# Will this change to a Trainium2 kernel pass its check?

The kernel runs 3 model parts in a row (switch, bloom560, glmedge) on the 8 cores of one Trainium2 chip. It is written with Tile and Bass and kept as a source tree under src/, which a build step joins into one file. The check builds it, runs it in the instruction-level simulator with the race detector on, and compares the outputs with a reference. The source before the change passes.

## The change

~~~diff
--- a/src/common/exchange.py
+++ b/src/common/exchange.py
@@ -2,32 +2,38 @@
 from concourse.replica_groups import get_cc_xor_peer_info
 from src.common.arena import BF
 from src.common.kernel import CORES
-def exchange(k, parts, **pattern):
-    sent = k.nc.gpsimd.remote_dma_broadcast_local_sem_inc * len(parts)
-    with k.tc.collective(replica_groups=CORES, shared_outs=[out for out, _ in parts], sems=len(parts) + 1) as cc:
+def exchange(k, parts, then=None, moves=(), **pattern):
+    n, sent = len(parts), k.nc.gpsimd.remote_dma_broadcast_local_sem_inc * len(parts)
+    outs = [out for out, _ in parts] + [every for _, every, _ in moves]
+    with k.tc.collective(replica_groups=CORES, shared_outs=outs, sems=n + 1 + len(moves)) as cc:
         for (out, in_), sem in zip(parts, cc.sems):
-            inc = cc.remote_dma_broadcast_einops(out, in_, remote_sem=sem, local_sem=cc.sems[-1], **pattern)
+            inc = cc.remote_dma_broadcast_einops(out, in_, remote_sem=sem, local_sem=cc.sems[n], **pattern)
             cc.wait_inc(sem, inc, acquire=[out])
-        cc.wait_inc(cc.sems[-1], sent, acquire_for_writing=[in_ for _, in_ in parts], block_collective=True)
+        cc.wait_inc(cc.sems[n], sent, acquire_for_writing=[in_ for _, in_ in parts], block_collective=True)
+        if then:
+            then()
+            send_to_rank0(k, cc, moves, cc.sems[n + 1 :])
 def on_rank0(k, work):
     for arm in k.tc.SwitchCoreId([mybir.EngineType.SP], n=128):
         if arm.logical % 8 == 0:
             work()
 def to_rank0(k, moves):
-    tc = k.tc
-    with tc.collective(replica_groups=CORES, shared_outs=[every for _, every, _ in moves], sems=len(moves), stream=moves[0][0].tensor.name) as cc:
-        for arm in tc.SwitchCoreId([mybir.EngineType.Pool], n=128):
-            rank = arm.logical % 8
-            if rank:
-                peer = get_cc_xor_peer_info(arm.logical, rank, node_id_4=arm.node_id_4)
-                route = dict(pid=peer.peer_pid, routing_id=peer.peer_routing_id, dma_engine_mask=peer.peer_dma_mask)
-                for (part, _, place), sem in zip(moves, cc.sems):
-                    cc.remote_dma(place(rank), part, remote_sem=sem, **route)
-                continue
+    with k.tc.collective(replica_groups=CORES, shared_outs=[every for _, every, _ in moves], sems=len(moves), stream=moves[0][0].tensor.name) as cc:
+        send_to_rank0(k, cc, moves, cc.sems, barrier=True)
+def send_to_rank0(k, cc, moves, sems, barrier=False):
+    for arm in k.tc.SwitchCoreId([mybir.EngineType.Pool], n=128):
+        rank = arm.logical % 8
+        if rank:
+            peer = get_cc_xor_peer_info(arm.logical, rank, node_id_4=arm.node_id_4)
+            route = dict(pid=peer.peer_pid, routing_id=peer.peer_routing_id, dma_engine_mask=peer.peer_dma_mask)
+            for (part, _, place), sem in zip(moves, sems):
+                cc.remote_dma(place(rank), part, remote_sem=sem, **route)
+            continue
+        if barrier:
             cc.wait_entry_barrier(synchronizes=[])
-            masks = [get_cc_xor_peer_info(arm.logical ^ r, r, node_id_4=arm.node_id_4).peer_dma_mask for r in range(1, 8)]
-            for (_, every, _), sem in zip(moves, cc.sems):
-                cc.wait_inc(sem, sum(mask.bit_count() for mask in masks), acquire=[every])
+        masks = [get_cc_xor_peer_info(arm.logical ^ r, r, node_id_4=arm.node_id_4).peer_dma_mask for r in range(1, 8)]
+        for (_, every, _), sem in zip(moves, sems):
+            cc.wait_inc(sem, sum(mask.bit_count() for mask in masks), acquire=[every])
 class Rows:
     def __init__(self, k, tile, out):
         self.k, self.tile = k, tile
@@ -47,9 +53,9 @@
     def own(self):
         for tile, _, cols in self.tiles:
             self.k.nc.scalar.dma_start(out=self.out[0:16, cols], in_=tile[0:16, :])
-    def send(self):
+    def moves(self):
         place = lambda every: lambda rank: every[16 * rank : 16 * rank + 16, :]
-        to_rank0(self.k, [(tile[0:16, :], every[:, :], place(every)) for tile, every, _ in self.tiles])
+        return [(tile[0:16, :], every[:, :], place(every)) for tile, every, _ in self.tiles]
     def store(self):
         for _, every, cols in self.tiles:
             self.k.nc.sync.dma_start(out=self.out[16:, cols], in_=every[16:, :])
--- a/src/common/stream.py
+++ b/src/common/stream.py
@@ -1,4 +1,4 @@
-RING = 16
+RING = 8
 class Stream:
     def __init__(self, tc):
         self.queue = tc.nc.sync
--- a/src/glmedge/front.py
+++ b/src/glmedge/front.py
@@ -17,17 +17,18 @@
     one = dve(v.tensor_copy(a.y1b[:, lo:mid], a.ps[:, lo:mid]))
     finished(k, dve, "y1b")
     dve.wait(v, one)
-    first = dve(mean_square(nc, v, a.junk3[:], a.y1b[:, lo:mid], R, a.r3[:, 0:1]))
+    dve.wait(v, dve(mean_square(nc, v, a.junk3[:], a.y1b[:, lo:mid], R, a.r3[:, 0:1])))
+    first = dve(v.tensor_scalar(a.r3[:, 0:1], a.r3[:, 0:1], EPS, None, op0=ALU.add))
     beside()
-    dve.wait(v, first)
     pe.wait(s, done[1])
-    act.wait(v, act(mean_square(nc, s, a.gate3[:, 0:512], a.ps[:, mid:hi], R, a.r3[:, 1:2])))
-    total = dve(v.tensor_scalar(a.r3[:, 0:1], a.r3[:, 0:1], a.r3[:, 1:2], EPS, op0=ALU.add, op1=ALU.add))
+    squared = act(mean_square(nc, s, a.gate3[:, 0:512], a.ps[:, mid:hi], R, a.r3[:, 1:2]))
+    act.wait(v, squared)
     two = dve(v.tensor_copy(a.y1b[:, mid:hi], a.ps[:, mid:hi]))
     finished(k, dve, "y1b")
-    dve.wait(s, total)
-    act.wait(s, act(s.activation(a.r3[:, 0:1], a.r3[:, 0:1], ACTF.Ln)))
-    rstd = act(s.activation(a.r3[:, 0:1], a.r3[:, 0:1], ACTF.Exp, scale=-0.5))
+    act.wait(s, squared)
+    dve.wait(s, first)
+    act.wait(s, act(s.activation(a.r3[:, 1:2], a.r3[:, 1:2], ACTF.Ln, bias=a.r3[:, 0:1])))
+    rstd = act(s.activation(a.r3[:, 0:1], a.r3[:, 1:2], ACTF.Exp, scale=-0.5))
     dve.wait(v, two)
     return rstd
 def scale(k, rstd):
--- a/src/schedule.py
+++ b/src/schedule.py
@@ -30,9 +30,7 @@
         y1.send()
         glm.feed(k)
         on_rank0(k, lambda: (y1.own(), y1.store()))
-        exchange(k, [(a.parts3_0[:], a.part3_0[:]), (a.parts3_1[:], a.part3_1[:])], rearrange="R (S j) f -> S (R j) f", sizes=dict(j=16))
-        glm.finish(k)
-        y2.own()
-        y2.send()
+        parts = [(a.parts3_0[:], a.part3_0[:]), (a.parts3_1[:], a.part3_1[:])]
+        exchange(k, parts, lambda: (glm.finish(k), y2.own()), y2.moves(), rearrange="R (S j) f -> S (R j) f", sizes=dict(j=16))
         on_rank0(k, y2.store)
 
--- a/src/switch/outproj.py
+++ b/src/switch/outproj.py
@@ -21,10 +21,13 @@
     for i, (lo, hi) in enumerate(WIDE):
         pe.wait(s, ticks[i])
         squared = act(mean_square(nc, s, a.junk_s[:, lo:hi], a.ps[:, lo:hi], D, a.rr[:, i : i + 1]))
-    act.wait(v, squared)
-    dve.wait(s, dve(v.tensor_scalar(a.rr[:, 0:1], a.rr[:, 0:1], a.rr[:, 1:2], EPS, op0=ALU.add, op1=ALU.add)))
-    act.wait(s, act(s.activation(a.rr[:, 0:1], a.rr[:, 0:1], ACTF.Ln)))
-    rstd = act(s.activation(a.rr[:, 0:1], a.rr[:, 0:1], ACTF.Exp, scale=-0.5))
+        if i == 0:
+            act.wait(v, squared)
+            first = dve(v.tensor_scalar(a.rr[:, 0:1], a.rr[:, 0:1], EPS, None, op0=ALU.add))
+    act.wait(s, squared)
+    dve.wait(s, first)
+    act.wait(s, act(s.activation(a.rr[:, 1:2], a.rr[:, 1:2], ACTF.Ln, bias=a.rr[:, 0:1])))
+    rstd = act(s.activation(a.rr[:, 0:1], a.rr[:, 1:2], ACTF.Exp, scale=-0.5))
     warm(k, 6, 6)
     act.wait(v, rstd)
     act.wait(s, rstd)
@@ -37,5 +40,4 @@
             rows = a.ps[:, 1024 * (h + 1) + lo : 1024 * (h + 1) + hi]
             pe.wait(eng, pe(nc.tensor.matmul(rows, a.sel[:, h, :], a.h1[:, lo:hi], start=True, stop=True)))
             c(copy(a.sent[:, h, lo:hi], rows))
-    warm(k, 6, 9)
 
--- a/src/switch/route.py
+++ b/src/switch/route.py
@@ -9,6 +9,7 @@
     st.load(a.gown, a.gown[:], src(g, k.pid_sp * 256, (2048, 4), (8, 32), (1, 8)))
 def masks(k):
     nc, a, v, dve, ps = k.nc, k.a, k.nc.vector, k.dve, k.a.bank(7)
+    warm(k, 6, 1)
     v.tensor_copy(a.gownf[:], a.gown[:])
     v.tensor_scalar(a.mall[:], a.gall[:], 0.0, None, op0=ALU.not_equal)
     dve.wait(v, dve(v.tensor_scalar(a.counti[:, 1:2], a.counti[:, 0:1], 2, 7, op0=ALU.logical_shift_right, op1=ALU.bitwise_and)))
@@ -18,7 +19,6 @@
     v.tensor_copy(a.mine[:, 0:1], a.sums[:, bass.ds(k.pid, 1)])
     dve.wait(v, dve(v.tensor_scalar(a.owner[:], a.count[:, 0:8].unsqueeze(2).broadcast_to([128, 8, 16]), a.core[:], None, op0=ALU.is_equal)))
     dve.wait(nc.tensor, dve(v.tensor_tensor(a.split[:], a.owner[:, :, 0:8], a.sums[:].unsqueeze(1).broadcast_to([128, 8, 8]), op=ALU.mult)))
-    warm(k, 6, 2)
     nc.tensor.matmul(ps[:, 0:8], a.below[:], a.mown[:], start=True, stop=True)
     nc.tensor.matmul(ps[:, 16:17], a.owner[:].rearrange("p d j -> p (d j)"), a.mine[:, 0:1], start=True, stop=True)
     k.pe.wait(v, k.pe(nc.tensor.matmul(ps[0:1, 64:128], a.ones[:, 0:1], a.split[:].rearrange("p r c -> p (r c)"), start=True, stop=True)))
--- a/src/switch/sections.py
+++ b/src/switch/sections.py
@@ -109,15 +109,16 @@
         outproj.begin(k)
         touch(k, pe="wo1", act="sent", dve="h1", bank=6, spare=5)
         warm(k, 6, 2)
-        ticks = outproj.project(k)
-        outproj.select(k, ticks)
+        constants.build_rows(k)
+        route.gated(k)
+        k.dve(k.nc.vector.tensor_copy(a.gm1f[:], a.gm1[:]))
+        ready = route.receiver(k)
+        outproj.select(k, outproj.project(k))
         finished(k, k.act, "sent")
         finished(k, k.dve, "sent")
         resume(k)
-        constants.build_rows(k)
-        route.gated(k)
-        k.dve(k.nc.vector.tensor_copy(a.gm1f[:], a.gm1[:]))
-        route.turn(k, route.receiver(k))
+        route.turn(k, ready)
+        warm(k, 6, 8)
 def expert(k):
     nc, a = k.nc, k.a
     with section(
~~~

## Review

The diff changes the exchange collective, the stream ring, two rstd computations, and the order of set-up work in dispatch in sections.py. This read asks how schedule.py orders the sections and the collectives around them.

~~~text
$ cat -n src/schedule.py | sed -n '1,60p'
1	from src.bloom560 import sections as bloom
2	from src.common.exchange import Blocks, Rows, exchange, on_rank0
3	from src.glmedge import sections as glm
4	from src.switch import sections as switch
5	from src.switch.fallback import fallback, read_flag
6	HEADS, ROWS = "R p S t -> S p R t", "R (S j) a f -> S (R j) a f"
7	def run(k):
8	    a = k.a
9	    y0, y1 = Rows(k, a.y0b, k.outs[0]), Rows(k, a.y1b, k.outs[1])
10	    y2 = Blocks(k, [(a.y2_0, a.y2all_0, slice(0, 1024)), (a.y2_1, a.y2all_1, slice(1024, 2048))], k.outs[2])
11	    with k.tc.manual_schedule():
12	        switch.attend(k)
13	        exchange(k, [(a.got1[:], a.mix1[:])], rearrange=HEADS)
14	        switch.dispatch(k)
15	        exchange(k, [(a.sent_in[:], a.sent[:])], rearrange=ROWS, sizes=dict(j=16))
16	        flag = read_flag(k)
17	        switch.expert(k)
18	        exchange(k, [(a.back_in[:], a.back[:])], rearrange=ROWS, sizes=dict(j=16))
19	        fallback(k, flag)
20	        bloom.begin(k)
21	        halves = enumerate((a.zall2_0, a.zall2_1))
22	        exchange(k, [(out[:].rearrange("p r k t -> p r (k t)"), a.z2t[:, c, :, :].rearrange("p k t -> p (k t)")) for c, out in halves], repeat="R p f -> S p R f")
23	        bloom.attend(k)
24	        y0.own()
25	        exchange(k, [(a.got2[:], a.mix2[:])], rearrange=HEADS)
26	        y0.send()
27	        bloom.feed(k)
28	        on_rank0(k, y0.store)
29	        exchange(k, [(a.x4n[:], a.z4[1:32:2, :])], repeat="R j f -> S (R j) f")
30	        y1.send()
31	        glm.feed(k)
32	        on_rank0(k, lambda: (y1.own(), y1.store()))
33	        exchange(k, [(a.parts3_0[:], a.part3_0[:]), (a.parts3_1[:], a.part3_1[:])], rearrange="R (S j) f -> S (R j) f", sizes=dict(j=16))
34	        glm.finish(k)
35	        y2.own()
36	        y2.send()
37	        on_rank0(k, y2.store)
~~~

The change moves set-up work in sections.py. This read asks how dispatch and expert run, including the lines the change moves.

~~~text
$ cat -n src/switch/sections.py | sed -n '80,159p'
80	        keys[0][0].wait(nc.tensor, keys[0][1])
81	        qkv.project_v(k, 0, x, range(2))
82	        second_k = qkv.project(k, qkv.K, 1, x)
83	        queries = qkv.queries(k, 0, first_q, on_act=True)
84	        k.dve.wait(nc.vector, sides)
85	        own = qkv.own(k, 0, queries)
86	        first_v = qkv.project_v(k, 0, x, range(2, 4))
87	        keys.append(qkv.keys(k, 1, second_k, on_act=True))
88	        first_v = qkv.values(k, 0, first_v, ones)
89	        for ticket in got_b:
90	            nc.vector.wait_ge(*ticket)
91	        k.pool.wait(nc.vector, zeros)
92	        k.pool.wait(nc.scalar, zeros)
93	        k.pool.wait(nc.tensor, late)
94	        attention.Attention(k, x, ones, {0: [*keys, (k.dve, own)], 1: [(k.act, first_v)]}).run()
95	def dispatch(k):
96	    a = k.a
97	    with section(
98	        k, "switch_dispatch",
99	        pe="ps ident selg compact xo got1 wo1 sel h1 zeros below mown owner mine ones split blocks nrowb",
100	        act="ps zeros junk_s rr h1",
101	        dve="ps gown gownf mown rank sel pos16 selg gall mall sums mine core owner split nrow nrowb cnt ncmax row16 same16 counti gm1 gm1f val compact count comb expand h1 rr",
102	    ):
103	        rest(k, "mix1")
104	        bloom_load.load_up(k, (1,))
105	        bloom_load.load_out_projection(k, (0,))
106	        route.masks(k)
107	        route.sender(k)
108	        finished(k, k.dve, "flag")
109	        outproj.begin(k)
110	        touch(k, pe="wo1", act="sent", dve="h1", bank=6, spare=5)
111	        warm(k, 6, 2)
112	        ticks = outproj.project(k)
113	        outproj.select(k, ticks)
114	        finished(k, k.act, "sent")
115	        finished(k, k.dve, "sent")
116	        resume(k)
117	        constants.build_rows(k)
118	        route.gated(k)
119	        k.dve(k.nc.vector.tensor_copy(a.gm1f[:], a.gm1[:]))
120	        route.turn(k, route.receiver(k))
121	def expert(k):
122	    nc, a = k.nc, k.a
123	    with section(
124	        k, "switch_experts",
125	        pe="ps sent_in compact hc w_e_gate w_e_up hid1 w_e_down expand eo zeros",
126	        act="ps zeros gm1f hc relu1 eo back wraw2 ga2f wqkv2",
127	        dve="ps gm1f hc relu1 hid1 eo back alibi2 slope2 ga2 gx2 gm2 bm2 ga2f gx2f gm2f bm2f wqkv2 wext2",
128	        pool="hid1 alibi2",
129	    ):
130	        touch(k, pe="compact", act="hc relu1", dve="hid1")
131	        warm(k, 5, 5)
132	        tail = k.pool(nc.gpsimd.memset(a.hid1[:, :, experts.SLOTS :], 0.0))
133	        got_down = load.load_expert(k, "down")
134	        bloom_load.load_out_projection(k, (1,))
135	        bloom_load.load_up(k, (3, 4, 5, 6))
136	        ready = experts.compaction(k)
137	        aside = prepare.alongside(k)
138	        hid = experts.gate_up(k, ready, aside)
139	        for _ in aside:
140	            pass
141	        experts.expand(k, hid, experts.down(k, hid, tail, got_down))
~~~

The moved lines call route.gated and route.receiver. This read asks which tiles, banks and waits those functions use.

~~~text
$ cat -n src/switch/route.py | sed -n '1,80p'
1	import concourse.bass as bass
2	from src.common.arena import BF
3	from src.common.kernel import ALU, AX, src
4	from src.common.warm import warm
5	from src.switch.config import SLOTS, WINDOW
6	def load_gates(k):
7	    g, st, a = k.ins["switch_gates"], k.stream, k.a
8	    st.load(a.gall, a.gall[:], g[:, :].rearrange("(p i) c -> p i c", i=8))
9	    st.load(a.gown, a.gown[:], src(g, k.pid_sp * 256, (2048, 4), (8, 32), (1, 8)))
10	def masks(k):
11	    nc, a, v, dve, ps = k.nc, k.a, k.nc.vector, k.dve, k.a.bank(7)
12	    v.tensor_copy(a.gownf[:], a.gown[:])
13	    v.tensor_scalar(a.mall[:], a.gall[:], 0.0, None, op0=ALU.not_equal)
14	    dve.wait(v, dve(v.tensor_scalar(a.counti[:, 1:2], a.counti[:, 0:1], 2, 7, op0=ALU.logical_shift_right, op1=ALU.bitwise_and)))
15	    v.tensor_copy(a.core[:], a.counti[:, 1:2])
16	    v.tensor_scalar(a.mown[:], a.gown[:], 0.0, None, op0=ALU.not_equal)
17	    dve.wait(v, dve(v.tensor_reduce(a.sums[:], a.mall[:].rearrange("p i c -> p c i"), axis=AX.X, op=ALU.add)))
18	    v.tensor_copy(a.mine[:, 0:1], a.sums[:, bass.ds(k.pid, 1)])
19	    dve.wait(v, dve(v.tensor_scalar(a.owner[:], a.count[:, 0:8].unsqueeze(2).broadcast_to([128, 8, 16]), a.core[:], None, op0=ALU.is_equal)))
20	    dve.wait(nc.tensor, dve(v.tensor_tensor(a.split[:], a.owner[:, :, 0:8], a.sums[:].unsqueeze(1).broadcast_to([128, 8, 8]), op=ALU.mult)))
21	    warm(k, 6, 2)
22	    nc.tensor.matmul(ps[:, 0:8], a.below[:], a.mown[:], start=True, stop=True)
23	    nc.tensor.matmul(ps[:, 16:17], a.owner[:].rearrange("p d j -> p (d j)"), a.mine[:, 0:1], start=True, stop=True)
24	    k.pe.wait(v, k.pe(nc.tensor.matmul(ps[0:1, 64:128], a.ones[:, 0:1], a.split[:].rearrange("p r c -> p (r c)"), start=True, stop=True)))
25	def sender(k):
26	    nc, a, v, dve, pe, ps = k.nc, k.a, k.nc.vector, k.dve, k.pe, k.a.bank(7)
27	    warm(k, 6, 3)
28	    dve(v.tensor_copy(a.nrowb[:, 0:1], ps[:, 16:17]))
29	    v.tensor_copy(a.nrow[:, 0:1], ps[:, 16:17])
30	    v.tensor_copy(a.cnt[0:1, :], ps[0:1, 64:128])
31	    ranks = dve(v.scalar_tensor_tensor(a.rank[:], ps[:, 0:8], 1.0, a.mown[:], op0=ALU.add, op1=ALU.mult))
32	    dve.wait(nc.tensor, ranks)
33	    before = pe(nc.tensor.matmul(ps[:, 17:18], a.blocks[:], a.nrowb[:, 0:1], start=True, stop=True))
34	    dve.wait(v, ranks)
35	    dve.wait(v, dve(v.tensor_scalar(a.rank[:], a.rank[:], -1.0, None, op0=ALU.add)))
36	    wide = lambda x: x.unsqueeze(2).broadcast_to([128, 8, 16])
37	    for h in range(2):
38	        sel, pos = a.sel[:, h, :].rearrange("p (c j) -> p c j", c=8), a.pos16[:, h, :].unsqueeze(1).broadcast_to([128, 8, 16])
39	        last = v.tensor_tensor(sel, wide(a.rank[:]), pos, op=ALU.is_equal)
40	    dve(last)
41	    pe.wait(v, before)
42	    v.tensor_copy(a.nrow[:, 1:2], ps[:, 17:18])
43	    overflow(k)
44	def gated(k):
45	    a, v = k.a, k.nc.vector
46	    for h in range(2):
47	        sel, selg = (x[:, h, :].rearrange("p (c j) -> p c j", c=8) for x in (a.sel, a.selg))
48	        last = v.tensor_tensor(selg, sel, a.gown[:].unsqueeze(2).broadcast_to([128, 8, 16]), op=ALU.mult)
49	    return k.dve(last)
50	def receiver(k):
51	    a, v, dve = k.a, k.nc.vector, k.dve
52	    dve.wait(v, dve.n)
53	    v.tensor_scalar(a.val[:, 0, :], a.row16[:], a.nrow[:, 0:1], None, op0=ALU.is_lt)
54	    dve.wait(v, dve(v.tensor_scalar(a.val[:, 1, :], a.row16[:], a.nrow[:, 1:2], 1.0, op0=ALU.add, op1=ALU.add)))
55	    dve.wait(v, dve(v.tensor_tensor(a.val[:, 0, :], a.val[:, 0, :], a.val[:, 1, :], op=ALU.mult)))
56	    dve.wait(v, dve(v.tensor_scalar(a.val[:, 0, :], a.val[:, 0, :], -1.0, None, op0=ALU.add)))
57	    v.tensor_scalar(a.compact[:, 0, :], a.count[:], a.val[:, 0, 0:1], None, op0=ALU.is_equal)
58	    return dve(v.tensor_scalar(a.compact[:, 1, :], a.count[:], a.val[:, 0, 1:2], None, op0=ALU.is_equal))
59	def overflow(k):
60	    a, v, dve = k.a, k.nc.vector, k.dve
61	    one = lambda i: a.ncmax[0:1, i : i + 1]
62	    v.tensor_reduce(one(9), a.cnt[0:1, :], axis=AX.X, op=ALU.max)
63	    dve.wait(v, dve(v.tensor_reduce(a.ncmax[0:1, 0:8], a.cnt[0:1, :].rearrange("p (r c) -> p c r", c=8), axis=AX.X, op=ALU.add)))
64	    dve.wait(v, dve(v.tensor_reduce(one(8), a.ncmax[0:1, 0:8], axis=AX.X, op=ALU.max)))
65	    dve.wait(v, dve(v.tensor_scalar(one(8), one(8), float(SLOTS), None, op0=ALU.is_gt)))
66	    dve.wait(v, dve(v.tensor_scalar(one(9), one(9), float(WINDOW), None, op0=ALU.is_gt)))
67	    dve.wait(v, dve(v.tensor_tensor(one(10), one(8), one(9), op=ALU.max)))
68	    dve(v.tensor_copy(a.flag[0:1, 0:1], one(10)))
69	def turn(k, ready):
70	    nc, a, v = k.nc, k.a, k.nc.vector
71	    bank = a.bank(7, dtype=BF)
72	    k.dve.wait(nc.tensor, ready)
73	    for h in range(2):
74	        nc.tensor.transpose(bank[:, 128 * h : 128 * h + 128], a.selg[:, h, :], a.ident[:])
75	        for s in range(2):
76	            last = nc.tensor.transpose(bank[:, 256 + 256 * s + 128 * h : 384 + 256 * s + 128 * h], a.compact[:, h, 128 * s : 128 * s + 128], a.ident[:])
77	    k.pe.wait(v, k.pe(last))
78	    v.tensor_copy(a.comb[:].rearrange("p h t -> p (h t)"), bank[:, 0:256])
79	    k.dve(v.tensor_copy(a.expand[:].rearrange("p s h t -> p (s h t)"), bank[:, 256:768]))
~~~

The change also rewrites the rstd chain in select and drops its last warm. This read asks how outproj.py is written and which waits stand there.

~~~text
$ cat -n src/switch/outproj.py | sed -n '1,60p'
1	from src.common.arena import BF
2	from src.common.kernel import ACTF, ALU
3	from src.common.norm import mean_square
4	from src.common.warm import warm
5	from src.switch.config import D, EPS
6	WIDE = ((0, 512), (512, 768))
7	def begin(k):
8	    for lo, hi in WIDE:
9	        k.nc.tensor.matmul(k.a.ps[:, lo:hi], k.a.ident[:], k.a.xo[:, lo:hi], start=True, stop=False)
10	def project(k):
11	    nc, a = k.nc, k.a
12	    ticks = []
13	    for lo, hi in WIDE:
14	        for r in range(8):
15	            last = nc.tensor.matmul(a.ps[:, lo:hi], a.got1[:, r, :], a.wo1[:, r, lo:hi], start=False, stop=r == 7)
16	        ticks.append(k.pe(last))
17	    return ticks
18	def select(k, ticks):
19	    nc, a, pe, act, dve = k.nc, k.a, k.pe, k.act, k.dve
20	    v, s = nc.vector, nc.scalar
21	    for i, (lo, hi) in enumerate(WIDE):
22	        pe.wait(s, ticks[i])
23	        squared = act(mean_square(nc, s, a.junk_s[:, lo:hi], a.ps[:, lo:hi], D, a.rr[:, i : i + 1]))
24	    act.wait(v, squared)
25	    dve.wait(s, dve(v.tensor_scalar(a.rr[:, 0:1], a.rr[:, 0:1], a.rr[:, 1:2], EPS, op0=ALU.add, op1=ALU.add)))
26	    act.wait(s, act(s.activation(a.rr[:, 0:1], a.rr[:, 0:1], ACTF.Ln)))
27	    rstd = act(s.activation(a.rr[:, 0:1], a.rr[:, 0:1], ACTF.Exp, scale=-0.5))
28	    warm(k, 6, 6)
29	    act.wait(v, rstd)
30	    act.wait(s, rstd)
31	    wide = dve(v.tensor_scalar_mul(a.h1[:, 0:512], a.ps[:, 0:512], a.rr[:, 0:1]))
32	    act.wait(nc.tensor, act(s.activation(a.h1[:, 512:D], a.ps[:, 512:D], ACTF.Copy, scale=a.rr[:, 0:1])))
33	    for lo, hi in WIDE[::-1]:
34	        if lo == 0:
35	            dve.wait(nc.tensor, wide)
36	        for h, eng, c, copy in ((1, v, dve, v.tensor_copy), (0, s, act, s.copy)):
37	            rows = a.ps[:, 1024 * (h + 1) + lo : 1024 * (h + 1) + hi]
38	            pe.wait(eng, pe(nc.tensor.matmul(rows, a.sel[:, h, :], a.h1[:, lo:hi], start=True, stop=True)))
39	            c(copy(a.sent[:, h, lo:hi], rows))
40	    warm(k, 6, 9)
~~~

The glmedge statistic chain is rewritten with a bias operand. This read asks how front.py in glmedge is ordered and who reads a.r3 there.

~~~text
$ cat -n src/glmedge/front.py | sed -n '1,70p'
1	import concourse.bass as bass
2	from src.common.kernel import ACTF, ALU
3	from src.common.order import finished
4	from src.common.norm import mean_square
5	from src.bloom560.outproj import HALVES
6	from src.glmedge.config import EPS, R
7	def constants(k):
8	    a, g, pool = k.a, k.nc.gpsimd, k.pool
9	    pool.wait(g, pool(g.memset(a.strip3[:], 0.0)))
10	    pool(g.affine_select(out=a.strip3[:], in_=a.strip3[:], pattern=[[-2, 240]], compare_op=ALU.not_equal, fill=1.0, base=223, channel_multiplier=1))
11	def own_rows(k):
12	    return k.dve(k.nc.vector.tensor_copy(k.a.own3[:], k.a.strip3[:, bass.ds(112 - k.pid * 16, 128)]))
13	def round_rows(k, done, beside):
14	    nc, a, pe, v, s, dve, act = k.nc, k.a, k.pe, k.nc.vector, k.nc.scalar, k.dve, k.act
15	    (lo, mid), (_, hi) = HALVES
16	    pe.wait(v, done[0])
17	    one = dve(v.tensor_copy(a.y1b[:, lo:mid], a.ps[:, lo:mid]))
18	    finished(k, dve, "y1b")
19	    dve.wait(v, one)
20	    first = dve(mean_square(nc, v, a.junk3[:], a.y1b[:, lo:mid], R, a.r3[:, 0:1]))
21	    beside()
22	    dve.wait(v, first)
23	    pe.wait(s, done[1])
24	    act.wait(v, act(mean_square(nc, s, a.gate3[:, 0:512], a.ps[:, mid:hi], R, a.r3[:, 1:2])))
25	    total = dve(v.tensor_scalar(a.r3[:, 0:1], a.r3[:, 0:1], a.r3[:, 1:2], EPS, op0=ALU.add, op1=ALU.add))
26	    two = dve(v.tensor_copy(a.y1b[:, mid:hi], a.ps[:, mid:hi]))
27	    finished(k, dve, "y1b")
28	    dve.wait(s, total)
29	    act.wait(s, act(s.activation(a.r3[:, 0:1], a.r3[:, 0:1], ACTF.Ln)))
30	    rstd = act(s.activation(a.r3[:, 0:1], a.r3[:, 0:1], ACTF.Exp, scale=-0.5))
31	    dve.wait(v, two)
32	    return rstd
33	def scale(k, rstd):
34	    k.act.wait(k.nc.vector, rstd)
35	    k.dve(k.nc.vector.tensor_scalar_mul(k.a.z4[0:32, :], k.a.y1b[0:32, :], k.a.r3[0:32, 0:1]))
~~~

The act, dve and pe counters carry the waits of the two rstd chains in this diff. This read asks how src/common/order.py defines section, finished and the counters.

~~~text
$ cat -n src/common/order.py | sed -n '1,80p'
1	from contextlib import contextmanager
2	class Counter:
3	    def __init__(self, tc, name, engine):
4	        self.sem, self.engine, self.n = tc.alloc_semaphore(name), engine, 0
5	        self.seen = {}
6	    def __call__(self, ins, by=1):
7	        ins.then_inc(self.sem, by)
8	        self.n += by
9	        return self.n
10	    def wait(self, engine, tick):
11	        if tick > self.seen.get(engine, 0):
12	            engine.wait_ge(self.sem, tick)
13	            self.seen[engine] = tick
14	    def reset(self):
15	        self.n, self.seen = 0, {}
16	def finished(k, counter, *names):
17	    k.early.setdefault((counter.sem, counter.n), []).extend(getattr(k.a, x)[:] for x in names)
18	@contextmanager
19	def section(k, name, **uses):
20	    counters = dict(pe=k.pe, act=k.act, dve=k.dve, pool=k.pool)
21	    for c in counters.values():
22	        c.reset()
23	    k.stream.reset()
24	    k.early, done = {}, {}
25	    with k.tc.tile_critical(name=name, done=done):
26	        yield
27	        for which, names in uses.items():
28	            c = counters[which]
29	            assert c.n, (name, which)
30	            done.setdefault((c.sem, c.n), []).extend(getattr(k.a, x)[:] for x in names.split())
31	        for key, tensors in (*k.early.items(), *k.stream.done.items()):
32	            done.setdefault(key, []).extend(tensors)
~~~

The change adds, moves and removes warm calls. This read asks what warm and touch in src/common/warm.py issue and on which bank.

~~~text
$ cat -n src/common/warm.py | sed -n '1,60p'
1	from src.common.kernel import ACTF
2	def warm(k, bank, n):
3	    out = k.a.bank(bank) if isinstance(bank, int) else bank
4	    for _ in range(n):
5	        k.nc.tensor.matmul(out, k.a.zeros[:, 0:128], k.a.zeros[:], start=True, stop=True)
6	def touch(k, pe="", act="", dve="", bank=7, spare=6):
7	    nc, column = k.nc, k.a.first_column
8	    for name in pe.split():
9	        nc.tensor.matmul(k.a.bank(bank)[0:1, 0:1], column(name), k.a.zeros[:, 0:1], start=True, stop=True)
10	    for names, eng, c, row in ((act, nc.scalar, k.act, 0), (dve, nc.vector, k.dve, 32)):
11	        cells = [column(name) for name in names.split()] + [k.a.bank(spare)[row : row + 1, 0:1]]
12	        for cell in cells:
13	            rows = slice(0, 128) if cell.shape[0] == 128 else slice(row, row + 1)
14	            last = eng.activation(cell, k.a.zeros[rows, 0:1], ACTF.Copy) if eng is nc.scalar else eng.memset(cell, 0.0)
15	        c.wait(eng, c(last))
16	    return k.dve.n
~~~

Hazards so far: final warm in dispatch has no pe tick before expert's touch with spare bank 6; rr and r3 chains. The touch helper writes the spare bank from act and dve, and dispatch now ends with warm(k, 6, 8) after the last pe tick. How do the docs describe tile_critical, its done map and its entry?

~~~text
$ grep -rnE 'tile_critical|done=|wait_critical_data_deps' docs
(library or docs, not printed)
~~~

The grep in docs pointed to 02-tile.md for critical sections with done. Does the entry of such a section wait for work after the last listed count?

~~~text
$ cat -n docs/trainium-docs/programming-models/02-tile.md | sed -n '116,172p'
(library or docs, not printed)
~~~

By 02-tile.md line 153, Tile holds later code that depends on what a section did with a tile listed in done until the value listed for that tile is reached. What stands between dispatch and expert in read_flag?

~~~text
$ cat -n src/switch/fallback.py | sed -n '1,70p'
1	import concourse.bass as bass
2	from src.common.arena import BF
3	from src.common.kernel import ACTF, ALU, chain
4	from src.switch.config import E, FT, KT
5	from src.switch.outproj import WIDE
6	def tokens(k):
7	    nc, a = k.nc, k.a
8	    turned = a.bank(2, dtype=BF)[:, 0:768]
9	    for t in range(KT):
10	        nc.tensor.transpose(turned[:, 128 * t : 128 * t + 128], a.h1[:, t::KT], a.ident[:])
11	    for t in range(KT):
12	        nc.vector.tensor_scalar_mul(a.ft[:, t, :], turned[:, 128 * t : 128 * t + 128], a.gm1f[:, t : t + 1])
13	    nc.vector.memset(a.facc[:], 0.0)
14	def part(k, e, m):
15	    nc, a, ins, out = k.nc, k.a, k.ins, k.a.bank(3)
16	    columns = bass.ds(m * 128, 128)
17	    for i, name in enumerate(("gate", "up")):
18	        nc.sync.dma_start(out=a.fw[:, i, :, :], in_=ins[f"switch_w_{name}"][bass.ds(e, 1), :, columns].rearrange("e (p k) f -> p (e k) f", p=128))
19	    nc.sync.dma_start(out=a.fd[:], in_=ins["switch_w_down"][bass.ds(e, 1), columns, :].rearrange("e p f -> p (e f)"))
20	    for i in range(2):
21	        chain(nc, out[:, 128 * i : 128 * i + 128], ((a.fw[:, i, t, :], a.ft[:, t, :]) for t in range(KT)))
22	    nc.scalar.activation(a.frelu[:], out[:, 0:128], ACTF.Relu)
23	    nc.vector.tensor_tensor(a.fhid[:], a.frelu[:], out[:, 128:256], op=ALU.mult)
24	    nc.vector.tensor_copy(a.fgate[:], a.gownf[:, bass.ds(e, 1)])
25	    for lo, hi in WIDE:
26	        y = a.ps[:, 2048 + lo : 2048 + hi]
27	        nc.tensor.matmul(y, a.fhid[:], a.fd[:, lo:hi], start=True, stop=True)
28	        nc.vector.scalar_tensor_tensor(a.facc[:, lo:hi], y, a.fgate[:], a.facc[:, lo:hi], op0=ALU.mult, op1=ALU.add)
29	def add(k):
30	    nc, a = k.nc, k.a
31	    nc.vector.tensor_copy(a.fterm[:, 0, :], a.facc[:])
32	    nc.vector.tensor_tensor(a.fterm[:, 1, :], a.facc[:], a.fterm[:, 0, :], op=ALU.subtract)
33	    for i in range(2):
34	        for lo, hi in WIDE:
35	            nc.tensor.matmul(a.ps[:, lo:hi], a.ident[:], a.fterm[:, i, lo:hi], start=False, stop=i == 1, skip_group_check=True)
36	    nc.vector.memset(a.comb[:], 0.0)
37	def read_flag(k):
38	    return k.nc.values_load(k.a.flag[0:1, 0:1], min_val=0, max_val=1)
39	def fallback(k, flag):
40	    with k.tc.If(flag != 0, preferred_fallthrough_block=False):
41	        tokens(k)
42	        with k.tc.For_i(0, E, 1) as e, k.tc.For_i(0, FT, 1) as m:
43	            part(k, e, m)
44	        add(k)
~~~

read_flag loads a.flag and shows no PE wait. The trailing warm after the last pe tick is weighed against how the simulator judges unordered PSUM writes. What do the docs say of the race detector and of ordering between engines in PSUM?

~~~text
$ grep -rnE '[Rr]ace detector|detect_races|race_detect|RaceDetect' docs
(library or docs, not printed)
~~~

The grep hit in 02-psum.md line 206 states that unordered accesses by two engines to one bank and quadrant are reported as a PSUM bank conflict, whatever the bytes. The expert touch on bank 6 remains the heaviest hazard. Does the check report an unordered access there?

## Verdict

1. dispatch formerly ended with route.turn. The warm in select on bank 6 (outproj.py line 40) preceded turn's transposes, so the pe tick at route.py line 77 covered it in PE order.
2. Now warm(k, 6, 8) follows turn and has no tick (warm.py line 5). order.py lines 27 to 30 list ps at k.pe.n, which is turn's tick.
3. Later code that depends on what a section did with a tile listed in done is held for the value listed for it (02-tile.md line 153).
4. In expert, touch (sections.py line 130) uses the default spare=6. ACT then writes bank 6 row 0 and DVE row 32 (warm.py lines 10 to 14), waiting for turn's tick but not for the eight matmuls. read_flag and the sent exchange show no PE wait. 02-psum.md line 206 says such pairs are reported. This weighs most: a data race.
5. rr and r3: squared and first are both waited on before Ln, which adds columns 1 and 0; closed.
6. Moved receiver: turn's transposes still come after ready, since PE has by then waited for wide, a later dve tick, and ready is issued after the bank 7 reads in sender; closed.

Forecast: data race.

## The check

~~~text
tile_stack_switch_bloom560_glmedge.py: 40 modules, 1762 lines
E   concourse.bass_interp.WorkerRaceCondition: Worker process crashed during simulation: 1 (exit code 1), 2 (exit code 1), 3 (exit code 1), 4 (exit code 1), 5 (exit code 1), 6 (exit code 1), 7 (exit code 1), 8 (exit code 1)
E   Worker 1 raised bass_rust.PsumBankConflict: PSUM bank conflict (core 0): Activation WRITE(ps) and the earlier PE WRITE(ps) both use PSUM bank 6, partitions 0-31, and nothing orders them: the earlier instruction is PE instruction #413 and engine Activation is only synchronized with PE instructions through #409. Two engines may not access one 2048-byte PSUM bank within the same 32-partition quadrant at the same time, reads included and whether or not their bytes overlap (here partitions 0-127 on PE and 0-0 on Activation): the bank is one single-ported RAM per partition and the hardware does not arbitrate. On trn2 the NEFF runs to completion and NRT reports TRAINIUM_NC_ERROR_TYPE_PSUM_COLLISION (NRT_EXEC_COMPLETED_WITH_ERR, code 1004), a colliding read can return corrupted data and a colliding Activation or DVE write is mostly dropped; measured for every pairing of a PE write, an Activation read or write and a DVE read or write in one block, clean across quadrants and across banks. Order the two with a semaphore wait, or put them on different banks. (neuron-cc's scheduler fences suc
E   Prior Instruction I-1246 :  PE Matmult out=[dt.float32@ps_set+3072:[[4096, 128], [1, 512]]] in=[dt.bfloat16@timed_kernel/zeros_106_set:[[512, 128], [1, 512]], dt.bfloat16@timed_kernel/zeros_106_set:[[512, 128], [1, 128]]] start_tensor_calc=True stop_tensor_calc=True tile_size=(128, 128) tile_position=(0, 0)  layer=timed_kernel
E   Current Instruction I-1283 : ACT Activation wait:S[DMAHOSTGEN0_88]>=16 out=[dt.float32@ps_set+3072:[[4096, 1], [1, 1]]] in=[dt.bfloat16@timed_kernel/zeros_106_set:[[512, 1], [1, 1]], 0, 1, 0] func=ActivationFunctionType.Copy  update:S[act]++1 layer=timed_kernel
E   Prior WRITE AP: PhysicalAccessPattern(ap=[[4096, 128], [1, 512]], offset=3072, dtype=dt.float32, dynamic_ap_info=None, memref='ps', memsetref='ps_set', shape_register=None, bass_ap=None)
E   Current WRITE AP: PhysicalAccessPattern(ap=[[4096, 1], [1, 1]], offset=3072, dtype=dt.float32, dynamic_ap_info=None, memref='ps', memsetref='ps_set', shape_register=None, bass_ap=None)
E   Prior Instruction Traceback:
E     File "test_sim_stack_switch_bloom560_glmedge.py", line 1161, in test_tile_stack_switch_bloom560_glmedge
E       _rtest()
E     File "test_sim_stack_switch_bloom560_glmedge.py", line 867, in test_tile_stack_switch_bloom560_glmedge
E       _ret = tile_stack_switch_bloom560_glmedge_kernel(tc, ins, outs)
E     File "src/main.py:29, in tile_stack_switch_bloom560_glmedge_kernel
E       schedule__run(k)
E     File "src/schedule.py:14, in schedule__run
E       switch_sections__dispatch(k)
E     File "src/switch/sections.py:121, in switch_sections__dispatch
E       common_warm__warm(k, 6, 8)
E     File "src/common/warm.py:5, in common_warm__warm
E       k.nc.tensor.matmul(out, k.a.zeros[:, 0:128], k.a.zeros[:], start=True, stop=True)
E   Current Instruction Traceback:
E     File "test_sim_stack_switch_bloom560_glmedge.py", line 1161, in test_tile_stack_switch_bloom560_glmedge
E       _rtest()
E     File "test_sim_stack_switch_bloom560_glmedge.py", line 867, in test_tile_stack_switch_bloom560_glmedge
E       _ret = tile_stack_switch_bloom560_glmedge_kernel(tc, ins, outs)
E     File "src/main.py:29, in tile_stack_switch_bloom560_glmedge_kernel
E       schedule__run(k)
E     File "src/schedule.py:17, in schedule__run
E       switch_sections__expert(k)
E     File "src/switch/sections.py:131, in switch_sections__expert
E       common_warm__touch(k, pe="compact", act="hc relu1", dve="hid1")
E     File "src/common/warm.py:14, in common_warm__touch
E       last = eng.activation(cell, k.a.zeros[rows, 0:1], common_kernel__ACTF.Copy) if eng is nc.scalar else eng.memset(cell, 0.0)
E   (The other workers' errors are in this exception's `raised`, and on stderr.)
1 failed
~~~

## Finding the cause

The check reported a PsumBankConflict on bank 6 between the warm at sections.py line 121 and the expert touch at line 131. Does check.log name any other kind of error among the workers?

~~~text
$ grep -rnE 'raised |Conflict|SemaphoreRace|RaceCondition|WARN|warning|nothing orders' check.log
445:E   concourse.bass_interp.WorkerRaceCondition: Worker process crashed during simulation: 1 (exit code 1), 2 (exit code 1), 3 (exit code 1), 4 (exit code 1), 5 (exit code 1), 6 (exit code 1), 7 (exit code 1), 8 (exit code 1)
446:E   Worker 1 raised bass_rust.PsumBankConflict: PSUM bank conflict (core 0): Activation WRITE(ps) and the earlier PE WRITE(ps) both use PSUM bank 6, partitions 0-31, and nothing orders them: the earlier instruction is PE instruction #413 and engine Activation is only synchronized with PE instructions through #409. 
~~~

The message counts PE instructions: 413 for the warm against 409 as the last one Activation is synchronized with. What do the changed lines of dispatch in sections.py look like, with their numbers?

~~~text
$ cat -n src/switch/sections.py | sed -n '94,144p'
94	        attention.Attention(k, x, ones, {0: [*keys, (k.dve, own)], 1: [(k.act, first_v)]}).run()
95	def dispatch(k):
96	    a = k.a
97	    with section(
98	        k, "switch_dispatch",
99	        pe="ps ident selg compact xo got1 wo1 sel h1 zeros below mown owner mine ones split blocks nrowb",
100	        act="ps zeros junk_s rr h1",
101	        dve="ps gown gownf mown rank sel pos16 selg gall mall sums mine core owner split nrow nrowb cnt ncmax row16 same16 counti gm1 gm1f val compact count comb expand h1 rr",
102	    ):
103	        rest(k, "mix1")
104	        bloom_load.load_up(k, (1,))
105	        bloom_load.load_out_projection(k, (0,))
106	        route.masks(k)
107	        route.sender(k)
108	        finished(k, k.dve, "flag")
109	        outproj.begin(k)
110	        touch(k, pe="wo1", act="sent", dve="h1", bank=6, spare=5)
111	        warm(k, 6, 2)
112	        constants.build_rows(k)
113	        route.gated(k)
114	        k.dve(k.nc.vector.tensor_copy(a.gm1f[:], a.gm1[:]))
115	        ready = route.receiver(k)
116	        outproj.select(k, outproj.project(k))
117	        finished(k, k.act, "sent")
118	        finished(k, k.dve, "sent")
119	        resume(k)
120	        route.turn(k, ready)
121	        warm(k, 6, 8)
122	def expert(k):
123	    nc, a = k.nc, k.a
124	    with section(
125	        k, "switch_experts",
126	        pe="ps sent_in compact hc w_e_gate w_e_up hid1 w_e_down expand eo zeros",
127	        act="ps zeros gm1f hc relu1 eo back wraw2 ga2f wqkv2",
128	        dve="ps gm1f hc relu1 hid1 eo back alibi2 slope2 ga2 gx2 gm2 bm2 ga2f gx2f gm2f bm2f wqkv2 wext2",
129	        pool="hid1 alibi2",
130	    ):
131	        touch(k, pe="compact", act="hc relu1", dve="hid1")
132	        warm(k, 5, 5)
133	        tail = k.pool(nc.gpsimd.memset(a.hid1[:, :, experts.SLOTS :], 0.0))
134	        got_down = load.load_expert(k, "down")
135	        bloom_load.load_out_projection(k, (1,))
136	        bloom_load.load_up(k, (3, 4, 5, 6))
137	        ready = experts.compaction(k)
138	        aside = prepare.alongside(k)
139	        hid = experts.gate_up(k, ready, aside)
140	        for _ in aside:
141	            pass
142	        experts.expand(k, hid, experts.down(k, hid, tail, got_down))
~~~

A tick on the last warm would use the matmul that warm issues. How does arena.py define bank and ps?

~~~text
$ cat -n src/common/arena.py | sed -n '1,45p'
1	from concourse import mybir
2	BF, F32, I32 = mybir.dt.bfloat16, mybir.dt.float32, mybir.dt.int32
3	SIZE = {BF: 2, F32: 4, I32: 4}
4	BYTES = 210_944
5	W0 = 0
6	WD2, WU2, WO2, WQ2 = 0, 65_536, 131_072, 147_456
7	A0 = 158_208
8	C0 = 206_848
9	def nbytes(free, dtype):
10	    n = SIZE[dtype]
11	    for x in free:
12	        n *= x
13	    return n
14	class Arena:
15	    def __init__(self, tc, *plans):
16	        nc = tc.nc
17	        nc.alloc_sbuf_tensor("arena", [128, BYTES], mybir.dt.uint8)
18	        base = nc.sbuf_base - BYTES
19	        self.plan = {}
20	        for plan in plans:
21	            for name, (offset, free, dtype) in plan.items():
22	                assert name not in self.plan and offset % 32 == 0 and offset + nbytes(free, dtype) <= BYTES, name
23	                self.plan[name] = (offset, free, dtype)
24	                setattr(self, name, nc.alloc_sbuf_tensor_at(name, [128, *free], dtype, offset=base + offset))
25	        self.ps = nc.alloc_psum_tensor("ps", [128, 4096], F32)
26	    def first_column(self, name):
27	        column = getattr(self, name)[:]
28	        while len(column.shape) > 2:
29	            column = column[:, 0]
30	        return column[:, 0:1]
31	    def bank(self, b, n=1, dtype=F32):
32	        view = self.ps[:, 512 * b : 512 * (b + n)]
33	        return view if dtype == F32 else view.bitcast(dtype)
34	def stack(base, *items, end=BYTES):
35	    plan, at = {}, base
36	    for name, free, dtype in items:
37	        plan[name] = (at, free, dtype)
38	        at += -(-nbytes(free, dtype) // 32) * 32
39	    assert at <= end, (items[-1][0], at, end)
40	    return plan
~~~

The grep of check.log printed the bank 6 conflict as raised by worker 1 and no other worker's error; arena.py line 25 shows ps as one tensor. Does a pe tick on the last of the eight warm matmuls let the check pass this point, and what does it report next?

PsumBankConflict names PSUM bank 6, partitions 0 to 31: the write by PE instruction 413, a matmul of warm(k, 6, 8) at sections.py line 121, and the Activation write of touch in expert, line 131 (warm.py line 14). Activation is synchronized with PE through 409 and no further. The change moved the closing warm from select to behind route.turn. warm.py line 5 issues matmuls without a tick, and the last pe tick of the section is turn's at route.py line 77. order.py line 30 lists ps at that count, so the section's done map declares bank 6 finished while the warm matmuls still write it. Before the change, turn's tick came later in PE order and covered them. The added line warm(k, 6, 8) set it off.

~~~diff
--- a/src/switch/sections.py
+++ b/src/switch/sections.py
@@ -118,7 +118,8 @@
         finished(k, k.dve, "sent")
         resume(k)
         route.turn(k, ready)
-        warm(k, 6, 8)
+        warm(k, 6, 7)
+        k.pe(k.nc.tensor.matmul(a.bank(6), a.zeros[:, 0:128], a.zeros[:], start=True, stop=True))
 def expert(k):
     nc, a = k.nc, k.a
     with section(
~~~

The bank 6 conflict should vanish, because the done count of ps now covers the eighth warm matmul and Activation waits for it. The kernel likely passes; the merged collective and the ring of eight remain the places where another error could still appear.

~~~text
tile_stack_switch_bloom560_glmedge.py: 40 modules, 1763 lines
Relative error of output 0 in the simulator: 4.139e-03
Relative error of output 1 in the simulator: 6.875e-03
Relative error of output 2 in the simulator: 7.987e-03
1 passed
~~~

## Why

The change put warm(k, 6, 8) behind route.turn at the end of dispatch in src/switch/sections.py. Those matmuls write bank 6 of ps and carry no tick (warm.py line 5), so the section's last pe count stayed at turn's tick (route.py line 77), and order.py line 30 lists ps at that count. In expert, touch writes bank 6 from Activation. The check raised PsumBankConflict: Activation was synchronized with PE through instruction 409, while the warm matmul it named was 413. Giving the last of the eight matmuls a pe tick, with nothing else altered, made the check pass.

In these runs, the check failed where no pe tick followed the closing warm on bank 6 in dispatch, and passed where its last matmul carried one.

Read before the verdict: src/schedule.py:1-60, src/switch/sections.py:80-159, src/switch/route.py:1-80, src/switch/outproj.py:1-60, src/glmedge/front.py:1-70, src/common/order.py:1-80, src/common/warm.py:1-60, docs/trainium-docs/programming-models/02-tile.md:116-172, src/switch/fallback.py:1-70.
